# Will this change to a Trainium2 kernel pass its check?

The kernel runs 3 model parts in a row (tinystar, lstm, stablelm) on the 8 cores of one Trainium2 chip. It is written with Tile and Bass and kept as a source tree under src/, which a build step joins into one file. The check builds it, runs it in the instruction-level simulator with the race detector on, and compares the outputs with a reference. The source before the change passes.

## The change

~~~diff
--- a/src/duet.py
+++ b/src/duet.py
@@ -37,37 +37,43 @@
     def spread(self, s):
         n = heads.rotate(s, self.sl)
         heads.spread(s, self.arena, self.c, self.sl, n)
-    def warm(self, n):
-        return lambda s: cell.warm(s, self.arena, self.c, self.ls, n)
     def pieces(self):
         low, high = (0, 1), (2, 3)
         return (
-            (self.pump(1), self.second_drive, self.own_inputs(0), self.by_step(2), self.by_step(3), self.drive(1, low), self.turn(2), self.warm(4)),
-            (self.pump(1), self.own_inputs(1), self.drive(1, high), self.turn(4), self.warm(6)),
-            (self.pump(1), self.project(0), self.first_rows, self.by_step(4), self.turn(4), self.warm(6)),
-            (self.pump(1), self.by_step(5), self.own_inputs(2), self.drive(2, low), self.drive(2, high), self.statistics, self.turn(3), self.warm(4)),
-            (self.pump(1), self.turned, self.by_step(6), self.turn(4), self.warm(6)),
-            (self.pump(1), self.by_step(7), self.own_inputs(3), self.drive(3, low), self.drive(3, high), self.qkv(0), self.warm(4)),
-            (self.pump(1), self.qkv(1), self.project(1), self.turn(4), self.warm(4)),
-            (self.pump(1), self.spread, self.project(2), self.turn(4), self.warm(6)),
+            (self.pump(1), self.second_drive, self.own_inputs(0), self.by_step(2), self.by_step(3), self.drive(1, low), self.turn(1)),
+            (self.pump(1), self.own_inputs(1), self.drive(1, high), self.turn(3)),
+            (self.pump(1), self.project(0), self.first_rows, self.by_step(4), self.by_step(5), self.drive(2, low), self.turn(2)),
+            (self.pump(1), self.own_inputs(2), self.drive(2, high), self.statistics, self.by_step(6), self.by_step(7), self.turn(3)),
+            (self.pump(1), self.own_inputs(3), self.turned, self.drive(3, low), self.turn(2)),
+            (self.pump(1), self.drive(3, high), self.qkv(0)),
+            (self.pump(1), self.qkv(1), self.project(1), self.turn(1)),
+            (self.pump(1), self.qkv(2), self.project(2)),
         )
-    def run(self, x, send_outputs):
+    def sends(self):
+        ls, sl, gather = self.ls, self.sl, self.exchange.gather
+        inputs = lambda n: lambda: start.send_inputs(ls, self.exchange, n)
+        tokens = lambda n: lambda: self.outputs.tokens(self.exchange, ls, n)
+        rows = lambda i: lambda: self.outputs.rows(self.exchange, ls, i)
+        return ((inputs(4), inputs(5)), (inputs(6), inputs(7)), (lambda: gather(sl.x[:], ls.first[:]),), (tokens(0), tokens(1)),
+                (tokens(2), tokens(3), rows(0)), (tokens(4), tokens(5)), (tokens(6), tokens(7), rows(1)), (rows(2),))
+    def run(self, x, outputs):
+        self.outputs = outputs
         lanes, arena, c, ls, sl = self.lanes, self.arena, self.c, self.ls, self.sl
         start.turned(lanes, arena, c, ls, x, self.exchange)
         start.start_state(lanes, arena, c, ls)
         with Section(lanes, "wait") as s:
-            self.keys.turn(s, 4)
-        for n, pieces in enumerate(self.pieces()):
-            steps.run(lanes, arena, c, ls, n, self.exchange, pieces)
-            if n == 2:
-                self.exchange.gather(sl.x[:], ls.first[:])
+            self.keys.turn(s, 5)
+        for n, (pieces, sends) in enumerate(zip(self.pieces(), self.sends())):
+            steps.run(lanes, arena, c, ls, n, self.exchange, pieces, sends)
             if n == 3:
                 norm.power(lanes, c, sl)
         with Section(lanes, "last_rows") as s:
             self.stream.pump(s, len(self.stream.loads) - self.stream.sent)
             self.keys.turn(s, 32 - self.keys.next)
+            self.spread(s)
             self.project(3)(s)
-        send_outputs()
+        outputs.rows(self.exchange, ls, 3)
+        outputs.store(0)
         with Section(lanes, "decode") as s:
             d = attend.Decode(s, arena, c, sl)
             d.prepare()
--- a/src/lstm/cell.py
+++ b/src/lstm/cell.py
@@ -2,6 +2,10 @@
 from src.lstm.config import CELL, FORGET, FT, IN, KT, OUT, PER, PITCH, SEQS
 def gates_of(arena, i):
     return arena.bank(2 * (i % 2), 2)
+def fold(s, p):
+    both = p.w_in[:, 0:2, :]
+    s.dve.mark(s.lanes.nc.vector.tensor_tensor(both, both, p.w_in[:, FT:KT, :], Alu.add))
+    s.done(s.dve, p.w_in)
 def by_step(s, lane, p, i, t):
     src = p.xt[2 * i + t]
     view = src[:].rearrange("p r (f b) -> p f b r", f=FT)
@@ -14,8 +18,8 @@
     s.claim(s.pe, ("inputs", i), ("gates", i % 2))
     for q in quarters:
         out = gates[:, q * PITCH + steps[0] * SEQS:q * PITCH + (steps[-1] + 1) * SEQS]
-        for k in range(KT):
-            nc.tensor.matmul(out, lhsT=p.w_in[:, k, q * P:(q + 1) * P], rhs=p.xs[i][:, steps[0]:steps[-1] + 1, k % FT, :], start=i > 0 and q % 2 == 0 and k == 0, stop=False,
+        for k in range(FT):
+            nc.tensor.matmul(out, lhsT=p.w_in[:, k, q * P:(q + 1) * P], rhs=p.xs[i][:, steps[0]:steps[-1] + 1, k, :], start=i > 0 and q % 2 == 0 and k == 0, stop=False,
                              skip_group_check=True)
         last = nc.tensor.matmul(out, lhsT=p.b_in[:, q * P:(q + 1) * P], rhs=c.ones[:, 0:len(steps) * SEQS], start=False, stop=False,
                                 skip_group_check=True)
@@ -31,11 +35,6 @@
                 first = s.pe.mark(last)
     s.done(s.pe, p.w_back, arena.pairs[i % 2], at=s.pe.mark(last))
     return first, s.pe.n
-def warm(s, arena, c, p, n):
-    s.claim(s.pe, 7)
-    for _ in range(n):
-        last = s.lanes.nc.tensor.matmul(arena.bank(7), lhsT=c.ident[:], rhs=p.w_back[:, 0, :], start=True, stop=True)
-    s.done(s.pe, p.w_back, c.ident, arena.pairs[3], at=s.pe.mark(last))
 def advance(s, arena, p, i, t, ready):
     nc, gates = s.lanes.nc, gates_of(arena, i)
     view = gates.rearrange("p (q n) -> p q n", n=PITCH)[:, :, t * SEQS:(t + 1) * SEQS]
--- a/src/lstm/plan.py
+++ b/src/lstm/plan.py
@@ -15,7 +15,7 @@
         self.prod = act.take("ls_prod", [P, 2, SEQS], F32)
         self.xsend = act.take("ls_xsend", [P, STEPS, FT, PER], BF16)
         self.yt = act.take("ls_yt", [P, 2, SEQS], BF16)
-        self.y1 = act.take("ls_y1", [SEQS, STEPS, P], BF16)
+        self.y1 = [act.take(f"ls_y1{i}", [SEQS, 2, P], BF16) for i in range(4)]
         self.y0 = arena.region("act", skip=46080).take("y0", [P, FT * P], BF16)
         const = arena.region("const", skip=11 * 1024)
         self.w_own = const.take("ls_w_own", [P, KT, P], BF16)
--- a/src/lstm/project.py
+++ b/src/lstm/project.py
@@ -20,10 +20,10 @@
         last = nc.tensor.transpose(ps[:, t * P:(t + 1) * P], p.yt[:, t, :], c.ident[:])
     n = s.pe.mark(last)
     s.act.wait(s.pe, n)
-    s.give(bank, s.act, s.act.mark(nc.scalar.copy(p.y1[:, 2 * i:2 * i + 2, :].rearrange("p t u -> p (t u)"), ps)))
+    s.give(bank, s.act, s.act.mark(nc.scalar.copy(p.y1[i][:].rearrange("p t u -> p (t u)"), ps)))
     s.done(s.pe, p.w_own, p.state[i], p.yt, c.ident, arena.pairs[bank // 2])
     s.done(s.dve, p.yt, p.b_own, p.xown, arena.pairs[bank // 2])
-    s.done(s.act, p.y1, arena.pairs[bank // 2])
+    s.done(s.act, p.y1[i], arena.pairs[bank // 2])
 def first_rows(s, arena, c, p, bank):
     nc = s.lanes.nc
     ps = arena.bank16(bank)[:, 0:P]
--- a/src/lstm/start.py
+++ b/src/lstm/start.py
@@ -1,5 +1,6 @@
 from src.common.order import Section
 from src.common.types import P
+from src.lstm import cell
 from src.lstm.config import EARLY, FIRST_I, FT, KT, PER, SEQS
 def turned(lanes, arena, c, p, x, exchange):
     nc = lanes.nc
@@ -42,6 +43,7 @@
         s.act.wait(s.pe, n)
         s.act.mark(nc.scalar.copy(p.cell[0][:], ps[:, 0:SEQS]))
         s.act.mark(nc.scalar.copy(p.b_own[:], ps[:, SEQS:SEQS + 1]))
+        cell.fold(s, p)
         s.done(s.pe, *p.h0, p.c0, p.b_row, c.ident, arena.pairs[2])
         s.done(s.dve, p.h0t, arena.pairs[2])
         s.done(s.act, p.cell[0], p.b_own, arena.pairs[2])
--- a/src/lstm/steps.py
+++ b/src/lstm/steps.py
@@ -1,8 +1,6 @@
 from src.common.order import Section
 from src.lstm import cell
-from src.lstm.config import EARLY, STEPS
-from src.lstm.start import send_inputs
-def run(lanes, arena, c, p, n, exchange, pieces):
+def run(lanes, arena, c, p, n, exchange, pieces, after):
     i, t = divmod(n, 2)
     with Section(lanes, f"step{n}") as s:
         if n == 0:
@@ -22,6 +20,6 @@
         for piece in pieces:
             piece(s)
     exchange.gather(p.state[i][:, t], p.send[t][:])
-    if EARLY + n < STEPS:
-        send_inputs(p, exchange, EARLY + n)
+    for piece in after:
+        piece()
 
--- /dev/null
+++ b/src/outputs.py
@@ -0,0 +1,25 @@
+from src.common.types import BF16, P
+from src.lstm.config import SEQS, STEPS
+from src.tinystar.config import D
+PARTS = 8
+class Outputs:
+    def __init__(self, nc, outs):
+        self.nc, self.outs = nc, outs
+        self.y0 = nc.dram_tensor("y0all", [P, 8, D], BF16, addr_space="Shared")
+        self.y1 = [nc.dram_tensor(f"y1all{i}", [SEQS, 8, 2 * P], BF16, addr_space="Shared") for i in range(STEPS // 2)]
+    def buffers(self):
+        return [self.y0[:, :, :], *(t[:, :, :] for t in self.y1)]
+    def tokens(self, exchange, ls, n):
+        cols = slice(n * D // PARTS, (n + 1) * D // PARTS)
+        exchange.gather(self.y0[:, :, cols], ls.y0[:, cols])
+    def rows(self, exchange, ls, i):
+        exchange.gather(self.y1[i][:, :, :], ls.y1[i][:].rearrange("b t u -> b (t u)"))
+    def store(self, n):
+        if n == 0:
+            self.nc.sync.dma_start(out=self.outs[0].rearrange("(i c) d -> i c d", c=8), in_=self.y0[:, :, :])
+        for i, t in enumerate(self.y1):
+            for k in range(2):
+                first = (2 * i + k) * SEQS
+                rows = self.outs[1][first:first + SEQS, :].rearrange("b (r u) -> b r u", u=P)
+                self.nc.sync.dma_start(out=rows, in_=t[:, :, k * P:(k + 1) * P])
+
--- a/src/schedule.py
+++ b/src/schedule.py
@@ -3,40 +3,40 @@
 from src.common.exchange import Exchange
 from src.common.order import Lanes, Section
 from src.common.stream import Stream
-from src.common.types import BF16, P
 from src.duet import Duet
+from src.outputs import PARTS, Outputs
 from src.lstm import load as lstm_load
-from src.lstm.config import SEQS, STEPS
+from src.lstm.config import STEPS
 from src.lstm.plan import Plan as LstmPlan
 from src.stablelm import load as stablelm_load
 from src.stablelm.keys import Keys
 from src.stablelm.plan import Plan as StablelmPlan
 from src.tinystar import layers as tinystar
 from src.tinystar import load as tinystar_load
-from src.tinystar.config import D
 from src.tinystar.plan import Plan as TinystarPlan
-SENDS = 2 + STEPS + STEPS + 1 + 2 + 2 + 1
+SENDS = 2 + STEPS + STEPS + 1 + PARTS + STEPS // 2 + 2 + 1
 def all_loads(ins, c, ts, ls, sl):
     first, second = tinystar_load.loads(ins, ts, 0), tinystar_load.loads(ins, ts, 1)
-    keys = stablelm_load.cache(sl.keys, ins["stablelm_k_past"])
+    halves = stablelm_load.cache(sl.keys, ins["stablelm_k_past"], 2)
+    keys = [halves[i:i + 2] for i in range(0, len(halves), 2)]
     values = stablelm_load.cache(sl.values, ins["stablelm_v_past"], 2)
     w_q, w_k, w_v, w_o = stablelm_load.weights(ins, sl)
     slots = ts.slots.tensors
     w_back, w_in, h0a, h0b, c0, *rest = lstm_load.loads(ins, c, ls)
     start = [w_v.over(slots[6]), w_in.over(slots[0]), w_back.over(slots[1]), h0a.over(slots[0]), h0b.over(slots[1]), c0.over(slots[6]), *rest]
     wkv, w_q1, w_o1 = second[:3]
-    return [*first, *keys[:2], wkv, w_q1, w_o1, *second[3:9], w_q, w_k, *keys[2:4], *second[9:], *keys[4:7], *start, keys[7], *values, w_o]
+    return [*first, *keys[0], *keys[1], wkv, w_q1, w_o1, *second[3:9], w_q, w_k, *keys[2], *keys[3], *second[9:], *keys[4], *start,
+            *(half for pair in keys[5:] for half in pair), *values, w_o]
 def run(tc, ins, outs):
     nc = tc.nc
     arena, lanes = Arena(nc), Lanes(tc)
     ts, ls, sl = TinystarPlan(arena), LstmPlan(arena), StablelmPlan(arena)
-    y0all = nc.dram_tensor("y0all", [P, 8, D], BF16, addr_space="Shared")
-    y1all = nc.dram_tensor("y1all", [SEQS, 8, STEPS * P], BF16, addr_space="Shared")
+    outputs = Outputs(nc, outs)
     c = Consts(lanes, arena)
     stream = Stream(lanes)
     stream.add(all_loads(ins, c, ts, ls, sl))
     keys = Keys(lanes, arena, c, sl)
-    buffers = [*(t[:] for t in (*ts.kvall, *ls.xt, *ls.state, sl.x, *sl.mixall, sl.y2all)), y0all[:, :, :], y1all[:, :, :]]
+    buffers = [*(t[:] for t in (*ts.kvall, *ls.xt, *ls.state, sl.x, *sl.mixall, sl.y2all)), *outputs.buffers()]
     vectors = lanes.dma("sl_vectors")
     with Exchange(tc, SENDS, buffers) as exchange:
         def between():
@@ -45,14 +45,7 @@
         def before_last():
             with Section(lanes, "sl_columns") as s:
                 stablelm_load.columns(s, arena, c, sl, 4)
-        tinystar.run(lanes, arena, c, ts, stream, exchange, ins, between, before_last)
-        def send_outputs():
-            exchange.gather(y0all[:, :, :], ls.y0[:])
-            exchange.gather(y1all[:, :, :], ls.y1[:].rearrange("b s u -> b (s u)"))
-            nc.sync.dma_start(out=outs[0].rearrange("(i c) d -> i c d", c=8), in_=y0all[:, :, :])
-            for n in range(STEPS):
-                rows = outs[1][n * SEQS:(n + 1) * SEQS, :].rearrange("b (r u) -> b r u", u=P)
-                nc.sync.dma_start(out=rows, in_=y1all[:, :, n * P:(n + 1) * P])
-        Duet(lanes, arena, c, ls, sl, keys, stream, exchange).run(ts.x, send_outputs)
+        tinystar.run(lanes, arena, c, ts, stream, exchange, ins, between, before_last, keys)
+        Duet(lanes, arena, c, ls, sl, keys, stream, exchange).run(ts.x, outputs)
     nc.sync.dma_start(out=outs[2][:, :], in_=sl.y2all[:].rearrange("b r n -> b (r n)"))
 
--- a/src/stablelm/heads.py
+++ b/src/stablelm/heads.py
@@ -20,21 +20,18 @@
         s.give(6 + h, lane)
         s.done(lane, p.ht, p.vec, arena.pairs[3])
     s.done(s.pe, p.xn, c.ident, arena.pairs[3])
-def project(s, arena, c, p, part):
+def project(s, arena, c, p, n):
     nc = s.lanes.nc
-    s.claim(s.pe, 6 + part)
-    for n in ((0, 1), (2,))[part]:
-        ps = arena.bank(6 + part)[:, n % 2 * OWN:(n % 2 + 1) * OWN]
-        for k in range(KT):
-            nc.tensor.matmul(ps, lhsT=p.ht[:, k, :], rhs=p.w[n][:, k, :], start=n != 1 and k == 0, stop=False, skip_group_check=True)
-        bias = p.bias[:, n * OWN:(n + 1) * OWN]
-        last = nc.tensor.matmul(ps, lhsT=c.ones[:, 0:P], rhs=bias, start=False, stop=True, skip_group_check=True)
-        s.done(s.pe, p.w[n], at=s.pe.mark(last))
-    lane, do = (s.dve, nc.vector.tensor_copy) if part else (s.act, nc.scalar.copy)
-    lane.wait(s.pe, s.pe.n)
-    cols = slice(0, 2 * OWN) if part == 0 else slice(2 * OWN, 3 * OWN)
-    s.give(6 + part, lane, lane.mark(do(p.qkv[:, cols], arena.bank(6 + part)[:, 0:cols.stop - cols.start])))
-    s.done(s.pe, p.ht, p.bias, c.ones, arena.pairs[3])
+    bank, cols = 6 + n % 2, slice(n * OWN, (n + 1) * OWN)
+    s.claim(s.pe, bank)
+    ps = arena.bank(bank)[:, 0:OWN]
+    for k in range(KT):
+        nc.tensor.matmul(ps, lhsT=p.ht[:, k, :], rhs=p.w[n][:, k, :], start=k == 0, stop=False)
+    k = s.pe.mark(nc.tensor.matmul(ps, lhsT=c.ones[:, 0:P], rhs=p.bias[:, cols], start=False, stop=True))
+    lane, do = (s.dve, nc.vector.tensor_copy) if n % 2 else (s.act, nc.scalar.copy)
+    lane.wait(s.pe, k)
+    s.give(bank, lane, lane.mark(do(p.qkv[:, cols], ps)))
+    s.done(s.pe, p.ht, p.w[n], p.bias, c.ones, arena.pairs[3])
     s.done(lane, p.qkv, arena.pairs[3])
 def rotate(s, p):
     nc = s.lanes.nc
--- a/src/stablelm/keys.py
+++ b/src/stablelm/keys.py
@@ -23,6 +23,7 @@
             k = s.pe.mark(last)
             lane.wait(s.pe, k)
             self.copied[q] = (lane, lane.mark((nc.scalar.copy if lane is s.act else nc.vector.tensor_copy)(block, ps)))
+            s.give(4 + q % 2, *self.copied[q])
             s.done(s.pe, tensor, self.c.ident, self.arena.pairs[2])
             s.done(lane, tensor, self.arena.pairs[2])
         self.next += n
--- a/src/tinystar/ffn.py
+++ b/src/tinystar/ffn.py
@@ -40,7 +40,7 @@
                                                 bias=p.vec[l][:, B_UP + t:B_UP + t + 1]))
         groups.append(n)
     return groups
-def run(lanes, arena, c, p, l, stream, loads):
+def run(lanes, arena, c, p, l, cached, stream, loads):
     pairs = arena.pairs
     with Section(lanes, f"out{l}") as s:
         w_o = p.slots.take()
@@ -52,6 +52,8 @@
         s.done(s.dve, pairs[1], *p.x)
     norm.power(lanes, c, p)
     with Section(lanes, f"ffn{l}") as s:
+        if l:
+            cached.turn(s, 3, (s.act,))
         tiles = normed(s, arena, c, p, l, G_M, B_M)
         s.done(s.dve, p.mv, p.xn)
         ups = [p.slots.take() for _ in range(4)]
--- a/src/tinystar/layers.py
+++ b/src/tinystar/layers.py
@@ -1,18 +1,18 @@
 from src.tinystar import attend, ffn, project, start
 from src.tinystar.config import E, LAYERS
-def run(lanes, arena, c, p, stream, exchange, ins, between, before_last):
+def run(lanes, arena, c, p, stream, exchange, ins, between, before_last, keys):
     gap, vectors = start.run(lanes, arena, c, p, stream, ins)
     for l in range(LAYERS):
-        project.run(lanes, arena, c, p, l)
+        project.run(lanes, arena, c, p, l, keys)
         exchange.gather(p.kvall[l][:], p.kv[:])
         if l == 0:
             start.later(lanes, arena, c, p, ins, gap, vectors)
-        attend.run(lanes, arena, c, p, l, stream, (7, 10)[l])
+        attend.run(lanes, arena, c, p, l, stream, (7, 12)[l])
         if l == 0:
             start.second_vectors(lanes, arena, c, p)
             lanes.nc.gpsimd.memset(p.qt[E:E + 1, :, :], 0.0)
             between()
         else:
             before_last()
-        ffn.run(lanes, arena, c, p, l, stream, ((1, 6), (1, 14))[l])
+        ffn.run(lanes, arena, c, p, l, keys, stream, ((1, 8), (1, 12))[l])
 
--- a/src/tinystar/project.py
+++ b/src/tinystar/project.py
@@ -47,9 +47,11 @@
     s.done(s.pe, p.ht, *arena.pairs[1:])
     s.done(s.dve, p.qt, p.vec[l])
     s.done(s.act, p.qt, p.vec[l])
-def run(lanes, arena, c, p, l):
+def run(lanes, arena, c, p, l, cached):
     norm.power(lanes, c, p)
     with Section(lanes, f"project{l}") as s:
+        if l:
+            cached.turn(s, 3, (s.act,))
         tiles = normed(s, arena, c, p, l, G_A, B_A)
         s.done(s.dve, p.mv, p.xn, *p.x)
         keys_values(s, arena, p, l, tiles)
~~~

## Review

The diff moves key turns into tinystar sections, folds w_in on the vector engine, splits y1 into four tiles, and sends outputs earlier. The first question is which files src/ holds, so that ordering code can be opened.

~~~text
$ wc -l src/*
    1 src/NAME
  206 src/build.py
   38 src/common/arena.py
   33 src/common/consts.py
   17 src/common/exchange.py
   27 src/common/norm.py
   61 src/common/order.py
   42 src/common/stream.py
    6 src/common/types.py
    7 src/common/vectors.py
   94 src/duet.py
   59 src/lstm/cell.py
    8 src/lstm/config.py
   18 src/lstm/load.py
   30 src/lstm/plan.py
   35 src/lstm/project.py
   47 src/lstm/start.py
   26 src/lstm/steps.py
    9 src/main.py
   57 src/schedule.py
  123 src/stablelm/attend.py
   10 src/stablelm/config.py
   96 src/stablelm/heads.py
   28 src/stablelm/keys.py
   41 src/stablelm/load.py
   15 src/stablelm/output.py
   51 src/stablelm/plan.py
  166 src/tinystar/attend.py
   14 src/tinystar/config.py
   67 src/tinystar/ffn.py
   17 src/tinystar/layers.py
   45 src/tinystar/load.py
   13 src/tinystar/out.py
   41 src/tinystar/plan.py
   59 src/tinystar/project.py
   62 src/tinystar/start.py
 1669 total
~~~

The listing shows 36 small files, with src/common/order.py holding 61 lines of ordering code. How do Lanes, Section, mark, wait, claim, give and done order the engines, and which counts do they use?

~~~text
$ cat -n src/common/order.py | sed -n '1,61p'
1	class Lane:
2	    def __init__(self, engine, sem):
3	        self.engine, self.sem, self.n, self.seen = engine, sem, 0, {}
4	    def mark(self, inst, by=1):
5	        inst.then_inc(self.sem, by)
6	        self.n += by
7	        return self.n
8	    def wait(self, other, n):
9	        if n > self.seen.get(other, 0):
10	            self.engine.wait_ge(other.sem, n)
11	            self.seen[other] = n
12	    def wait_self(self):
13	        self.wait(self, self.n)
14	class Lanes:
15	    def __init__(self, tc):
16	        nc = tc.nc
17	        self.tc, self.nc = tc, nc
18	        self.pe = Lane(nc.tensor, tc.alloc_semaphore("lane_pe"))
19	        self.act = Lane(nc.scalar, tc.alloc_semaphore("lane_act"))
20	        self.dve = Lane(nc.vector, tc.alloc_semaphore("lane_dve"))
21	        self.pool = Lane(nc.gpsimd, tc.alloc_semaphore("lane_pool"))
22	        self.sp = Lane(nc.sync, None)
23	        self.dmas = []
24	    def dma(self, name):
25	        lane = Lane(None, self.tc.alloc_semaphore(name))
26	        self.dmas.append(lane)
27	        return lane
28	class Section:
29	    def __init__(self, lanes, name):
30	        self.lanes, self.name, self.keys, self.credits, self.arrivals = lanes, name, {}, {}, {}
31	        self.pe, self.act, self.dve, self.pool, self.sp = lanes.pe, lanes.act, lanes.dve, lanes.pool, lanes.sp
32	    def _all(self):
33	        return [self.pe, self.act, self.dve, self.pool, self.sp, *self.lanes.dmas]
34	    def __enter__(self):
35	        for lane in self._all():
36	            lane.n, lane.seen = 0, {}
37	        self.guard = self.lanes.tc.tile_critical(name=self.name, done=self.keys)
38	        self.guard.__enter__()
39	        return self
40	    def done(self, lane, *tensors, at=None):
41	        self.keys.setdefault((lane.sem, lane.n if at is None else at), []).extend(t[:] for t in tensors)
42	    def give(self, what, lane, n=None):
43	        self.credits.setdefault(what, []).append((lane, lane.n if n is None else n))
44	    def claim(self, lane, *what):
45	        for one in what:
46	            for other, n in self.credits.pop(one, ()):
47	                lane.wait(other, n)
48	    def arrived(self, lane, tensor):
49	        for dma, n in self.arrivals.get(tensor.name, ()):
50	            lane.wait(dma, n)
51	    def load(self, lane, out, in_, *tensors, engine=None):
52	        n = lane.mark((engine or self.lanes.nc.sync).dma_start(out=out, in_=in_), 16)
53	        if tensors:
54	            self.done(lane, *tensors)
55	        return n
56	    def __exit__(self, *args):
57	        if args[0] is None:
58	            for lane in self._all():
59	                if lane.n:
60	                    self.keys.setdefault((lane.sem, lane.n), [])
61	        return self.guard.__exit__(*args)
~~~

A Section is a tile_critical whose done table names the count at which each tensor is finished, and counts restart at entry. In common/stream.py, how does pump issue loads, what does it report as done, and how does it know when a slot is free?

~~~text
$ cat -n src/common/stream.py | sed -n '1,42p'
1	RING = 10
2	class Load:
3	    def __init__(self, tensor, *copies):
4	        self.tensor, self.copies, self.names = tensor, copies, [tensor.name]
5	    def over(self, *tensors):
6	        self.names += [t.name for t in tensors]
7	        return self
8	class Slots:
9	    def __init__(self, tensors):
10	        self.tensors, self.put, self.got = tensors, 0, 0
11	    def free(self, s, *tensors):
12	        s.done(s.pe, *tensors)
13	        for t in tensors:
14	            s.give(t.name, s.pe)
15	    def load(self, view):
16	        self.put += 1
17	        t = self.tensors[(self.put - 1) % len(self.tensors)]
18	        return Load(t, (t[:], view))
19	    def halves(self, low, high):
20	        load = self.load(low)
21	        half = load.tensor.shape[0] // 2
22	        return Load(load.tensor, (load.tensor[0:half], low), (load.tensor[half:], high))
23	    def take(self):
24	        self.got += 1
25	        return self.tensors[(self.got - 1) % len(self.tensors)]
26	class Stream:
27	    def __init__(self, lanes):
28	        self.lanes = lanes
29	        self.rings = [lanes.dma(f"ring{i}") for i in range(RING)]
30	        self.loads, self.sent = [], 0
31	    def add(self, loads):
32	        self.loads += loads
33	    def pump(self, s, n=1):
34	        for load in self.loads[self.sent:self.sent + n]:
35	            lane = self.rings[self.sent % RING]
36	            s.sp.wait(lane, lane.n)
37	            s.claim(s.sp, *load.names)
38	            for out, in_ in load.copies:
39	                s.load(lane, out, in_)
40	            s.done(lane, load.tensor)
41	            s.arrivals.setdefault(load.tensor.name, []).append((lane, lane.n))
42	            self.sent += 1
~~~

In stablelm/keys.py, which banks, engines and waits does one turn use, and does any claim precede the writes into bank 4 and bank 5?

~~~text
$ cat -n src/stablelm/keys.py | sed -n '1,28p'
1	from src.common.types import P
2	from src.stablelm.config import CHUNK
3	BLOCK = 4
4	class Keys:
5	    def __init__(self, lanes, arena, c, p):
6	        self.nc, self.arena, self.c, self.p = lanes.nc, arena, c, p
7	        self.next, self.section, self.copied = 0, None, {}
8	    def turn(self, s, n, lanes=None):
9	        if self.section is not s:
10	            self.section, self.copied = s, {}
11	        nc, lanes = self.nc, lanes or (s.dve, s.act)
12	        for q in range(self.next, self.next + n):
13	            at, ps = q * BLOCK % CHUNK, self.arena.bank16(4 + q % 2)
14	            tensor = self.p.keys[q * BLOCK // CHUNK]
15	            block = tensor[:, at:at + BLOCK, :].rearrange("p b n -> p (b n)")
16	            lane = lanes[q % len(lanes)]
17	            s.arrived(s.pe, tensor)
18	            s.claim(s.pe, 4 + q % 2)
19	            if q - 2 in self.copied:
20	                s.pe.wait(*self.copied[q - 2])
21	            for i in range(8):
22	                last = nc.tensor.transpose(ps[:, i * P:(i + 1) * P], block[:, i * P:(i + 1) * P], self.c.ident[:])
23	            k = s.pe.mark(last)
24	            lane.wait(s.pe, k)
25	            self.copied[q] = (lane, lane.mark((nc.scalar.copy if lane is s.act else nc.vector.tensor_copy)(block, ps)))
26	            s.done(s.pe, tensor, self.c.ident, self.arena.pairs[2])
27	            s.done(lane, tensor, self.arena.pairs[2])
28	        self.next += n
~~~

In tinystar/project.py, which banks and claims follow the point where the change inserts cached.turn, and which of those lie in banks 4 and 5?

~~~text
$ cat -n src/tinystar/project.py | sed -n '1,59p'
1	from src.common import norm
2	from src.common.order import Section
3	from src.common.types import P, Act, Alu
4	from src.tinystar.config import B_A, B_KV, B_Q, D, E, G_A, HALF, HEADS, KT, PER, ROWS, SCALE
5	def normed(s, arena, c, p, l, gain, bias):
6	    vec = p.vec[l]
7	    ready = norm.centre(s, p.xn[:, 0:HALF], p.x[0][:], p)
8	    ready = norm.centre(s, p.xn[:, HALF:D], p.x[1][:], p)
9	    tiles = []
10	    for h, lane in enumerate((s.dve, s.act)):
11	        ps = arena.bank16(6 + h)
12	        n = norm.turn(s, c, 6 + h, ps, [p.xn[:, k::KT] for k in range(3 * h, 3 * h + 3)], ready)
13	        lane.wait(s.pe, n)
14	        for i in range(3):
15	            k = 3 * h + i
16	            out = norm.scale(s, lane, p.ht[:, k, :], ps[:, i * P:(i + 1) * P], vec[:, gain + k:gain + k + 1], vec[:, bias + k:bias + k + 1])
17	            tiles.append((lane, out))
18	    return tiles
19	def chain(s, out, weights, p, tiles):
20	    for k in range(KT):
21	        s.pe.wait(*tiles[k])
22	        last = s.lanes.nc.tensor.matmul(out, lhsT=weights(k), rhs=p.ht[:, k, :], start=k == 0, stop=k == KT - 1)
23	    return s.pe.mark(last)
24	def keys_values(s, arena, p, l, tiles):
25	    out = arena.bank(0)[:, 0:P]
26	    n = chain(s, out, lambda k: p.wkv[l][:, k, :], p, tiles)
27	    s.dve.wait(s.pe, n)
28	    s.dve.mark(s.lanes.nc.vector.tensor_scalar(p.kv[:], out, p.vec[l][:, B_KV:B_KV + 1], None, Alu.add))
29	    s.done(s.dve, p.kv, arena.pairs[0])
30	    s.done(s.pe, p.wkv[l], arena.pairs[0])
31	def queries(s, arena, p, l, w, tiles):
32	    nc = s.lanes.nc
33	    for n in range(HEADS // 2):
34	        out = arena.bank(2 + n)[:, 0:P]
35	        ready = chain(s, out, lambda k: w[:, k, n * P:(n + 1) * P], p, tiles)
36	        for half, lane in enumerate((s.act, s.dve)):
37	            h, rows = 2 * n + half, slice(half * E, (half + 1) * E)
38	            dst = p.qt[0:E, h // PER, :].rearrange("p (m h i) -> p m h i", h=PER, i=ROWS)[:, :, h % PER, :]
39	            src, bias = out[rows].rearrange("p (m i) -> p m i", i=ROWS), p.vec[l][rows, B_Q + h:B_Q + h + 1]
40	            lane.wait(s.pe, ready)
41	            if half:
42	                lane.mark(nc.vector.tensor_scalar(dst, src, SCALE, bias, Alu.mult, Alu.add))
43	            else:
44	                lane.mark(nc.scalar.activation(dst, src, Act.Identity, bias=bias, scale=SCALE))
45	            s.done(lane, arena.pairs[1 + n // 2])
46	    p.slots.free(s, w)
47	    s.done(s.pe, p.ht, *arena.pairs[1:])
48	    s.done(s.dve, p.qt, p.vec[l])
49	    s.done(s.act, p.qt, p.vec[l])
50	def run(lanes, arena, c, p, l):
51	    norm.power(lanes, c, p)
52	    with Section(lanes, f"project{l}") as s:
53	        tiles = normed(s, arena, c, p, l, G_A, B_A)
54	        s.done(s.dve, p.mv, p.xn, *p.x)
55	        keys_values(s, arena, p, l, tiles)
56	        s.done(s.pe, p.xn, c.ident)
57	        queries(s, arena, p, l, p.slots.take(), tiles)
58	        s.done(s.dve, p.ht, p.rstd)
59	        s.done(s.act, p.ht)
~~~

In tinystar/ffn.py, which banks and claims follow the point where the change inserts cached.turn in the second layer, and how are loads pumped there?

~~~text
$ cat -n src/tinystar/ffn.py | sed -n '1,67p'
1	from src.common import norm
2	from src.common.order import Section
3	from src.common.types import P, Act, Alu
4	from src.tinystar.config import B_M, B_UP, D, EPS, FFN, G_M, HALF, KT
5	from src.tinystar.project import normed
6	UP_BANKS = (4, 5, 0, 1, 4, 5)
7	def residual(s, arena, c, p, l, lhs, weights, row, ready):
8	    nc, n = s.lanes.nc, 6 * len(weights)
9	    for h in range(2):
10	        cols, out = slice(h * HALF, (h + 1) * HALF), arena.bank(2 + h)[:, 0:HALF]
11	        for k in range(n):
12	            ready(k)
13	            s.arrived(s.pe, weights[k // 6])
14	            nc.tensor.matmul(out, lhsT=lhs[:, k, :], rhs=weights[k // 6][:, k % 6, cols], start=k == 0, stop=False)
15	        bias = p.rows[l][:, row + cols.start:row + cols.stop]
16	        m = s.pe.mark(nc.tensor.matmul(out, lhsT=c.ones[:, 0:P], rhs=bias, start=False, stop=True))
17	        s.dve.wait(s.pe, m)
18	        s.dve.mark(nc.vector.tensor_tensor(p.x[h][:], p.x[h][:], out, Alu.add))
19	        s.dve.wait_self()
20	        s.dve.mark(nc.vector.bn_stats(p.st[:, h, :], p.x[h][:]))
21	def up(s, arena, p, l, weights, tiles):
22	    nc, groups = s.lanes.nc, []
23	    for g, bank in enumerate(UP_BANKS):
24	        if g >= 4:
25	            s.pe.wait(s.act, groups[g - 4])
26	        for i in range(4):
27	            t = 4 * g + i
28	            w = weights[t // 6][:, :, t % 6::6]
29	            for k in range(KT):
30	                s.pe.wait(*tiles[k])
31	                last = nc.tensor.matmul(arena.bank(bank)[:, i * P:(i + 1) * P], lhsT=w[:, k, :], rhs=p.ht[:, k, :], start=k == 0, stop=k == KT - 1)
32	            if i == 3 or t % 6 == 5:
33	                n = s.pe.mark(last)
34	            if t % 6 == 5:
35	                p.slots.free(s, weights[t // 6])
36	        s.act.wait(s.pe, n)
37	        for i in range(4):
38	            t = 4 * g + i
39	            n = s.act.mark(nc.scalar.activation(p.hid[:, t, :], arena.bank(bank)[:, i * P:(i + 1) * P], Act.Gelu_apprx_tanh,
40	                                                bias=p.vec[l][:, B_UP + t:B_UP + t + 1]))
41	        groups.append(n)
42	    return groups
43	def run(lanes, arena, c, p, l, stream, loads):
44	    pairs = arena.pairs
45	    with Section(lanes, f"out{l}") as s:
46	        w_o = p.slots.take()
47	        residual(s, arena, c, p, l, p.mix, [w_o], 0, lambda k: None)
48	        p.slots.free(s, w_o)
49	        stream.pump(s, loads[0])
50	        norm.finish_stats(s, p, EPS)
51	        s.done(s.pe, p.mix, p.rows[l], c.ones, pairs[1])
52	        s.done(s.dve, pairs[1], *p.x)
53	    norm.power(lanes, c, p)
54	    with Section(lanes, f"ffn{l}") as s:
55	        tiles = normed(s, arena, c, p, l, G_M, B_M)
56	        s.done(s.dve, p.mv, p.xn)
57	        ups = [p.slots.take() for _ in range(4)]
58	        groups = up(s, arena, p, l, ups, tiles)
59	        s.done(s.pe, p.ht, p.xn, pairs[0], pairs[2], pairs[3])
60	        s.done(s.act, p.ht, p.hid, p.vec[l], pairs[0], pairs[2], pairs[3])
61	        stream.pump(s, loads[1])
62	        downs = [p.slots.take() for _ in range(4)]
63	        residual(s, arena, c, p, l, p.hid, downs, D, lambda k: s.pe.wait(s.act, groups[k // 4]))
64	        p.slots.free(s, *downs)
65	        s.done(s.pe, p.hid, p.rows[l], pairs[1], c.ident, c.ones)
66	        norm.finish_stats(s, p, EPS)
67	        s.done(s.dve, p.ht, p.vec[l], pairs[1], pairs[3], *p.x)
~~~

The inserted turns use banks 4 and 5 with act copies; up and queries wait tile by tile, and the act marks of tiles[3] to tiles[5] come after those copies. Stream.pump moves the next n entries of a fixed list (n is 1 by default), so halved keys change counts. What order does schedule.py give that list?

~~~text
$ cat -n src/schedule.py | sed -n '1,57p'
1	from src.common.arena import Arena
2	from src.common.consts import Consts
3	from src.common.exchange import Exchange
4	from src.common.order import Lanes, Section
5	from src.common.stream import Stream
6	from src.common.types import BF16, P
7	from src.duet import Duet
8	from src.lstm import load as lstm_load
9	from src.lstm.config import SEQS, STEPS
10	from src.lstm.plan import Plan as LstmPlan
11	from src.stablelm import load as stablelm_load
12	from src.stablelm.keys import Keys
13	from src.stablelm.plan import Plan as StablelmPlan
14	from src.tinystar import layers as tinystar
15	from src.tinystar import load as tinystar_load
16	from src.tinystar.config import D
17	from src.tinystar.plan import Plan as TinystarPlan
18	SENDS = 2 + STEPS + STEPS + 1 + 2 + 2 + 1
19	def all_loads(ins, c, ts, ls, sl):
20	    first, second = tinystar_load.loads(ins, ts, 0), tinystar_load.loads(ins, ts, 1)
21	    keys = stablelm_load.cache(sl.keys, ins["stablelm_k_past"])
22	    values = stablelm_load.cache(sl.values, ins["stablelm_v_past"], 2)
23	    w_q, w_k, w_v, w_o = stablelm_load.weights(ins, sl)
24	    slots = ts.slots.tensors
25	    w_back, w_in, h0a, h0b, c0, *rest = lstm_load.loads(ins, c, ls)
26	    start = [w_v.over(slots[6]), w_in.over(slots[0]), w_back.over(slots[1]), h0a.over(slots[0]), h0b.over(slots[1]), c0.over(slots[6]), *rest]
27	    wkv, w_q1, w_o1 = second[:3]
28	    return [*first, *keys[:2], wkv, w_q1, w_o1, *second[3:9], w_q, w_k, *keys[2:4], *second[9:], *keys[4:7], *start, keys[7], *values, w_o]
29	def run(tc, ins, outs):
30	    nc = tc.nc
31	    arena, lanes = Arena(nc), Lanes(tc)
32	    ts, ls, sl = TinystarPlan(arena), LstmPlan(arena), StablelmPlan(arena)
33	    y0all = nc.dram_tensor("y0all", [P, 8, D], BF16, addr_space="Shared")
34	    y1all = nc.dram_tensor("y1all", [SEQS, 8, STEPS * P], BF16, addr_space="Shared")
35	    c = Consts(lanes, arena)
36	    stream = Stream(lanes)
37	    stream.add(all_loads(ins, c, ts, ls, sl))
38	    keys = Keys(lanes, arena, c, sl)
39	    buffers = [*(t[:] for t in (*ts.kvall, *ls.xt, *ls.state, sl.x, *sl.mixall, sl.y2all)), y0all[:, :, :], y1all[:, :, :]]
40	    vectors = lanes.dma("sl_vectors")
41	    with Exchange(tc, SENDS, buffers) as exchange:
42	        def between():
43	            with Section(lanes, "sl_small") as s:
44	                stablelm_load.small(s, ins, sl, vectors)
45	        def before_last():
46	            with Section(lanes, "sl_columns") as s:
47	                stablelm_load.columns(s, arena, c, sl, 4)
48	        tinystar.run(lanes, arena, c, ts, stream, exchange, ins, between, before_last)
49	        def send_outputs():
50	            exchange.gather(y0all[:, :, :], ls.y0[:])
51	            exchange.gather(y1all[:, :, :], ls.y1[:].rearrange("b s u -> b (s u)"))
52	            nc.sync.dma_start(out=outs[0].rearrange("(i c) d -> i c d", c=8), in_=y0all[:, :, :])
53	            for n in range(STEPS):
54	                rows = outs[1][n * SEQS:(n + 1) * SEQS, :].rearrange("b (r u) -> b r u", u=P)
55	                nc.sync.dma_start(out=rows, in_=y1all[:, :, n * P:(n + 1) * P])
56	        Duet(lanes, arena, c, ls, sl, keys, stream, exchange).run(ts.x, send_outputs)
57	    nc.sync.dma_start(out=outs[2][:, :], in_=sl.y2all[:].rearrange("b r n -> b (r n)"))
~~~

How many loads does tinystar/load.py produce for each layer, and in which slot order?

~~~text
$ cat -n src/tinystar/load.py | sed -n '1,45p'
1	import concourse.bass as bass
2	from src.common.stream import Load
3	from src.common.types import P, Alu
4	from src.tinystar.config import B_A, B_KV, B_M, B_Q, B_UP, D, E, G_A, G_M, HEADS, KT, SCALE
5	def first(s, ins, c, p, lane):
6	    view = ins["tinystar_x"].rearrange("(i c) d -> i c d", c=8)[:, bass.ds(c.pid, 1), :]
7	    return s.load(lane, p.xn[:], view.rearrange("i c d -> i (c d)"), p.xn)
8	def key_value_weights(ins, p, l):
9	    view = lambda name: ins[name][l, :, :].rearrange("(p k) n -> p k n", k=KT)
10	    return Load(p.wkv[l], (p.wkv[l][:, :, 0:E], view("tinystar_w_k")), (p.wkv[l][:, :, E:P], view("tinystar_w_v")))
11	def vectors(s, ins, p, l, lane):
12	    load = lambda out, in_: s.load(lane, out, in_, engine=None if l else s.lanes.nc.scalar)
13	    for at, name in ((G_A, "g_a"), (B_A, "b_a"), (G_M, "g_m"), (B_M, "b_m")):
14	        load(p.vec16[l][:, at:at + KT], ins["tinystar_" + name][l, :].rearrange("(p k) -> p k", k=KT))
15	    load(p.vec16[l][:, B_UP:B_Q].rearrange("p (b k) -> p b k", k=KT), ins["tinystar_b_up"][l, :].rearrange("(b p k) -> p b k", p=P, k=KT))
16	    heads = ins["tinystar_b_q"][l, :].rearrange("(h e) -> h e", e=E)
17	    for h, name in enumerate(("b_k", "b_v")):
18	        cols = slice(h * E, (h + 1) * E)
19	        load(p.vrows[l][0:HEADS, cols], heads)
20	        load(p.vrows[l][HEADS:HEADS + 1, cols], ins["tinystar_" + name][l:l + 1, :])
21	    for h, name in enumerate(("b_o", "b_down")):
22	        load(p.rows[l][0:1, h * D:(h + 1) * D], ins["tinystar_" + name][l:l + 1, :])
23	    s.done(lane, p.vrows[l], p.rows[l], p.vec16[l])
24	def vector_columns(s, arena, c, p, l, bank, lane):
25	    nc = s.lanes.nc
26	    n = HEADS + 1
27	    ps = arena.bank16(bank)[:, 0:n]
28	    s.pe.wait(lane, lane.n)
29	    k = s.pe.mark(nc.tensor.transpose(ps, p.vrows[l][:], c.ident[0:n, 0:n]))
30	    s.done(s.pe, p.vrows[l])
31	    s.dve.wait(lane, lane.n)
32	    s.dve.mark(nc.vector.tensor_copy(p.vec[l][:, 0:B_Q], p.vec16[l][:]))
33	    s.dve.wait(s.pe, k)
34	    s.dve.mark(nc.vector.tensor_scalar(p.vec[l][:, B_Q:B_KV], ps[:, 0:HEADS], SCALE, None, Alu.mult))
35	    s.dve.mark(nc.vector.tensor_copy(p.vec[l][:, B_KV:B_KV + 1], ps[:, HEADS:n]))
36	    s.done(s.dve, p.vec[l], p.vec16[l])
37	def blocks(ins, p, l):
38	    view = lambda name: ins[name][l, :, :].rearrange("(p k) n -> p k n", k=KT)
39	    up = view("tinystar_w_up")
40	    down = ins["tinystar_w_down"][l, :, :].rearrange("(b p k) n -> b p k n", p=P, k=KT)
41	    w_o = ins["tinystar_w_o"][l, :, :].rearrange("(u k e) n -> u e k n", u=2, e=E)
42	    loads = [p.slots.load(view("tinystar_w_q")), p.slots.halves(w_o[0], w_o[1])]
43	    return loads + [p.slots.load(up[:, :, b * D:(b + 1) * D]) for b in range(4)] + [p.slots.load(down[b]) for b in range(4)]
44	def loads(ins, p, l):
45	    return [key_value_weights(ins, p, l), *blocks(ins, p, l)]
~~~

Which lines over the whole of src/ call pump, take slots, build or free slots, or place the arena regions that the loads land in?

~~~text
$ grep -rnE 'pump\(|slots|region\(|Slots|skip=' src
src/duet.py:12:    def pump(self, n):
src/duet.py:13:        return lambda s: self.stream.pump(s, n)
src/duet.py:45:            (self.pump(1), self.second_drive, self.own_inputs(0), self.by_step(2), self.by_step(3), self.drive(1, low), self.turn(2), self.warm(4)),
src/duet.py:46:            (self.pump(1), self.own_inputs(1), self.drive(1, high), self.turn(4), self.warm(6)),
src/duet.py:47:            (self.pump(1), self.project(0), self.first_rows, self.by_step(4), self.turn(4), self.warm(6)),
src/duet.py:48:            (self.pump(1), self.by_step(5), self.own_inputs(2), self.drive(2, low), self.drive(2, high), self.statistics, self.turn(3), self.warm(4)),
src/duet.py:49:            (self.pump(1), self.turned, self.by_step(6), self.turn(4), self.warm(6)),
src/duet.py:50:            (self.pump(1), self.by_step(7), self.own_inputs(3), self.drive(3, low), self.drive(3, high), self.qkv(0), self.warm(4)),
src/duet.py:51:            (self.pump(1), self.qkv(1), self.project(1), self.turn(4), self.warm(4)),
src/duet.py:52:            (self.pump(1), self.spread, self.project(2), self.turn(4), self.warm(6)),
src/duet.py:67:            self.stream.pump(s, len(self.stream.loads) - self.stream.sent)
src/tinystar/start.py:33:    gap = arena.region("act", skip=36 * 1024).take("gap", [P, 2 * P], F32)
src/tinystar/start.py:39:        stream.pump(s, 2)
src/tinystar/project.py:46:    p.slots.free(s, w)
src/tinystar/project.py:57:        queries(s, arena, p, l, p.slots.take(), tiles)
src/tinystar/plan.py:1:from src.common.stream import Slots
src/tinystar/plan.py:6:        act = arena.region("act")
src/tinystar/plan.py:10:        act = arena.region("act", skip=12 * 1024)
src/tinystar/plan.py:31:        const = arena.region("const", skip=2048)
src/tinystar/plan.py:33:        late = arena.region("act", skip=43904)
src/tinystar/plan.py:40:        ring = arena.region("ring")
src/tinystar/plan.py:41:        self.slots = Slots([ring.take(f"ts_w{i}", [P, 6, D], BF16) for i in range(7)])
src/tinystar/ffn.py:35:                p.slots.free(s, weights[t // 6])
src/tinystar/ffn.py:46:        w_o = p.slots.take()
src/tinystar/ffn.py:48:        p.slots.free(s, w_o)
src/tinystar/ffn.py:49:        stream.pump(s, loads[0])
src/tinystar/ffn.py:57:        ups = [p.slots.take() for _ in range(4)]
src/tinystar/ffn.py:61:        stream.pump(s, loads[1])
src/tinystar/ffn.py:62:        downs = [p.slots.take() for _ in range(4)]
src/tinystar/ffn.py:64:        p.slots.free(s, *downs)
src/tinystar/attend.py:140:        stream.pump(s, loads)
src/tinystar/load.py:42:    loads = [p.slots.load(view("tinystar_w_q")), p.slots.halves(w_o[0], w_o[1])]
src/tinystar/load.py:43:    return loads + [p.slots.load(up[:, :, b * D:(b + 1) * D]) for b in range(4)] + [p.slots.load(down[b]) for b in range(4)]
src/schedule.py:24:    slots = ts.slots.tensors
src/schedule.py:26:    start = [w_v.over(slots[6]), w_in.over(slots[0]), w_back.over(slots[1]), h0a.over(slots[0]), h0b.over(slots[1]), c0.over(slots[6]), *rest]
src/common/arena.py:31:    def region(self, name, skip=0):
src/common/stream.py:8:class Slots:
src/common/stream.py:33:    def pump(self, s, n=1):
src/common/consts.py:7:        region = arena.region("const")
src/common/consts.py:12:        scratch = arena.region("ring")
(60 lines in all)
~~~

Counts: both layers give slots 0-6 then 0-2, and 3,4,5,6,0,1,2,3,4,5; new list index 34 starts w_v, and pumps 2+7+1+8+12+1+12 = 43 end at index 42, so three rest loads must suffice. How many loads does lstm/load.py return?

~~~text
$ cat -n src/lstm/load.py | sed -n '1,18p'
1	import concourse.bass as bass
2	from src.common.stream import Load
3	from src.common.types import P
4	from src.lstm.config import GATES, HID
5	def gate_columns(pid, w, src):
6	    view = src.rearrange("(k p) (g c u) -> p g c k u", p=P, g=4, c=8)
7	    return Load(w, *((w[:, :, q * P:(q + 1) * P], view[:, g, bass.ds(pid, 1), :, :].rearrange("p c k u -> p (c k) u")) for q, g in enumerate(GATES)))
8	def own(pid, view):
9	    return view[:, bass.ds(pid, 1)]
10	def loads(ins, c, p):
11	    bias = ins["lstm_b_in"].rearrange("(o g c u) -> o g c u", o=1, g=4, c=8)
12	    b_in = Load(p.b_in, *((p.b_in[:, q * P:(q + 1) * P], bias[:, g, bass.ds(c.pid, 1), :].rearrange("o c u -> o (c u)")) for q, g in enumerate(GATES)))
13	    c0 = own(c.pid, ins["lstm_c0"].rearrange("b (c u) -> b c u", c=8)).rearrange("b c u -> b (c u)")
14	    b_row = own(c.pid, ins["lstm_b_o"].rearrange("(o c n) -> o c n", o=1, c=8)).rearrange("o c n -> o (c n)")
15	    w_own = own(c.pid, ins["lstm_w_o"].rearrange("(k p) (c u) -> p c k u", p=P, c=8)).rearrange("p c k u -> p (c k) u")
16	    h0 = [Load(t, (t[:], ins["lstm_h0"][:, i * HID // 2:(i + 1) * HID // 2])) for i, t in enumerate(p.h0)]
17	    return [gate_columns(c.pid, p.w_back, ins["lstm_w_back"]), gate_columns(c.pid, p.w_in, ins["lstm_w_in"]), *h0, Load(p.c0, (p.c0[:], c0)),
18	            Load(p.b_row, (p.b_row[:], b_row)), b_in, Load(p.w_own, (p.w_own[:], w_own))]
~~~

The rest is b_row, b_in and w_own, so index 42 ends the start loads exactly. Open: in up, the one wait written before bank 4's k=0 matmul is for tiles[0], while turn q=4 (bank 4) is copied by act and not waited for. Does common/norm.py put act before tiles[0]?

~~~text
$ cat -n src/common/norm.py | sed -n '1,27p'
1	from src.common.types import P, Act, Alu
2	def stats(s, chunks, p, eps):
3	    for i, x in enumerate(chunks):
4	        s.dve.mark(s.lanes.nc.vector.bn_stats(p.st[:, i, :], x))
5	    finish_stats(s, p, eps)
6	def finish_stats(s, p, eps):
7	    nc = s.lanes.nc
8	    s.dve.wait_self()
9	    s.dve.mark(nc.vector.bn_aggr(p.mv[:], p.st[:]))
10	    s.dve.wait_self()
11	    s.dve.mark(nc.vector.tensor_scalar(p.rstd[:], p.mv[:, 1:2], eps, None, Alu.add))
12	    s.done(s.dve, p.st, p.mv, p.rstd)
13	def power(lanes, c, p):
14	    lanes.nc.gpsimd.tensor_tensor(p.rstd[:], p.rstd[:], c.minus_half[:], Alu.pow)
15	def centre(s, out, x, p):
16	    return s.dve.mark(s.lanes.nc.vector.tensor_scalar(out, x, p.mv[:, 0:1], p.rstd[:, 0:1], Alu.subtract, Alu.mult))
17	def turn(s, c, bank, ps, tiles, ready):
18	    s.claim(s.pe, bank)
19	    s.pe.wait(s.dve, ready)
20	    for n, t in enumerate(tiles):
21	        last = s.lanes.nc.tensor.transpose(ps[:, n * P:(n + 1) * P], t, c.ident[:])
22	    return s.pe.mark(last)
23	def scale(s, lane, out, ps, gain, bias):
24	    nc = s.lanes.nc
25	    if lane is s.dve:
26	        return lane.mark(nc.vector.tensor_scalar(out, ps, gain, bias, Alu.mult, Alu.add))
27	    return lane.mark(nc.scalar.activation(out, ps, Act.Identity, bias=bias, scale=gain))
~~~

norm.centre and the first three scales run on the vector engine, so tiles[0] to tiles[2] carry no act count. What does the run report for bank 4 in section ffn1, where up's waits for k=0 to k=2 name vector-engine marks?

## Verdict

1. The change puts cached.turn(s, 3, (s.act,)) ahead of normed in project1 (q 0-2) and ffn1 (q 3-5). keys.py:13 gives banks 4 + q % 2; act copies each bank out.
2. project1 is closed: keys_values (bank 0) waits on all six tiles; tiles[3] to tiles[5] are act marks after the copies, so queries reach banks 4 and 5 later.
3. ffn1 has no such chain. Of the turns' copies, PE waits for q=3's alone (at q=5: the new give makes the claim at keys.py:18 wait, and keys.py:20 then adds nothing). UP_BANKS starts with bank 4, and ffn.py:30 waits tile by tile: tiles[0] to tiles[2] are dve marks (project.py:10, norm.py:15-26). The k=0 matmul thus overwrites bank 4 without a wait for q=4's act copy; an act wait comes only at k=3. The new give(4) has no claim in up; norm.turn claims 6 and 7. Before, no turn stood there.
4. Closed: pumps 2+7+1+8+12+1+12 = 43 cover list indices 0-42, through w_own, so fold reads loaded w_in; keys[0] to keys[4] lie in that range too.
5. Open: fold's rounding.
6. Step 3 weighs most: PE write against act read of bank 4 in ffn1, likely a PSUM race report.

Forecast: data race.

## The check

~~~text
tile_stack_tinystar_lstm_stablelm.py: 33 modules, 1501 lines
E   concourse.bass_interp.WorkerRaceCondition: Worker process crashed during simulation: 1 (exit code 1), 2 (exit code 1), 3 (exit code 1), 4 (exit code 1), 5 (exit code 1), 6 (exit code 1), 7 (exit code 1), 8 (exit code 1)
E   Worker 1 raised bass_rust.PsumBankConflict: PSUM bank conflict (core 0): PE WRITE(banks45) and the earlier Activation READ(banks45) both use PSUM bank 4, partitions 0-31, and nothing orders them: the earlier instruction is Activation instruction #127 and engine PE is only synchronized with Activation instructions through #126. Two engines may not access one 2048-byte PSUM bank within the same 32-partition quadrant at the same time, reads included and whether or not their bytes overlap (here partitions 0-127 on Activation and 0-127 on PE): the bank is one single-ported RAM per partition and the hardware does not arbitrate. On trn2 the NEFF runs to completion and NRT reports TRAINIUM_NC_ERROR_TYPE_PSUM_COLLISION (NRT_EXEC_COMPLETED_WITH_ERR, code 1004), a colliding read can return corrupted data and a colliding Activation or DVE write is mostly dropped; measured for every pairing of a PE write, an Activation read or write and a DVE read or write in one block, clean across quadrants and across banks. Order the two with a semaphore wait, or put them on different banks. (neuron-cc's s
E   Prior Instruction I-1823 : ACT TensorCopy wait:S[ring3]>=32 out=[dt.bfloat16@timed_kernel/sl_k1_192_set:[[4096, 128], [1, 1024]]] in=[dt.bfloat16@banks45_set:[[2048, 128], [1, 1024]]]  update:S[lane_act]++1 layer=timed_kernel
E   Current Instruction I-1853 :  PE Matmult wait:S[ring8]>=32 out=[dt.float32@banks45_set:[[1024, 128], [1, 128]]] in=[dt.bfloat16@timed_kernel/ts_ht_101_set:[[768, 128], [1, 128]], dt.bfloat16@timed_kernel/ts_w5_136_set:[[4608, 128], [6, 128]]] start_tensor_calc=True stop_tensor_calc=False tile_size=(128, 128) tile_position=(0, 0)  layer=timed_kernel
E   Prior READ AP: PhysicalAccessPattern(ap=[[2048, 128], [1, 1024]], offset=0, dtype=dt.bfloat16, dynamic_ap_info=None, memref='banks45', memsetref='banks45_set', shape_register=None, bass_ap=None)
E   Current WRITE AP: PhysicalAccessPattern(ap=[[1024, 128], [1, 128]], offset=0, dtype=dt.float32, dynamic_ap_info=None, memref='banks45', memsetref='banks45_set', shape_register=None, bass_ap=None)
E   Prior Instruction Traceback:
E     File "test_sim_stack_tinystar_lstm_stablelm.py", line 1161, in test_tile_stack_tinystar_lstm_stablelm
E       _rtest()
E     File "test_sim_stack_tinystar_lstm_stablelm.py", line 867, in test_tile_stack_tinystar_lstm_stablelm
E       _ret = tile_stack_tinystar_lstm_stablelm_kernel(tc, ins, outs)
E     File "src/main.py:9, in tile_stack_tinystar_lstm_stablelm_kernel
E       schedule__run(tc, ins, outs)
E     File "src/schedule.py:48, in schedule__run
E       tinystar_layers__run(lanes, arena, c, ts, stream, exchange, ins, between, before_last, keys)
E     File "src/tinystar/layers.py:17, in tinystar_layers__run
E       tinystar_ffn__run(lanes, arena, c, p, l, keys, stream, ((1, 8), (1, 12))[l])
E     File "src/tinystar/ffn.py:56, in tinystar_ffn__run
E       cached.turn(s, 3, (s.act,))
E     File "src/stablelm/keys.py:25, in turn
E       self.copied[q] = (lane, lane.mark((nc.scalar.copy if lane is s.act else nc.vector.tensor_copy)(block, ps)))
E   Current Instruction Traceback:
E     File "test_sim_stack_tinystar_lstm_stablelm.py", line 1161, in test_tile_stack_tinystar_lstm_stablelm
E       _rtest()
E     File "test_sim_stack_tinystar_lstm_stablelm.py", line 867, in test_tile_stack_tinystar_lstm_stablelm
E       _ret = tile_stack_tinystar_lstm_stablelm_kernel(tc, ins, outs)
E     File "src/main.py:9, in tile_stack_tinystar_lstm_stablelm_kernel
E       schedule__run(tc, ins, outs)
E     File "src/schedule.py:48, in schedule__run
E       tinystar_layers__run(lanes, arena, c, ts, stream, exchange, ins, between, before_last, keys)
E     File "src/tinystar/layers.py:17, in tinystar_layers__run
E       tinystar_ffn__run(lanes, arena, c, p, l, keys, stream, ((1, 8), (1, 12))[l])
E     File "src/tinystar/ffn.py:60, in tinystar_ffn__run
E       groups = tinystar_ffn__up(s, arena, p, l, ups, tiles)
E     File "src/tinystar/ffn.py:31, in tinystar_ffn__up
E       last = nc.tensor.matmul(arena.bank(bank)[:, i * common_types__P:(i + 1) * common_types__P], lhsT=w[:, k, :], rhs=p.ht[:, k, :], start=k == 0, stop=k == tinystar_config__KT - 1)
E   (The other workers' errors are in this exception's `raised`, and on stderr.)
1 failed
~~~

## Finding the cause

The run answered that nothing orders the first up matmul of bank 4 with the act copy of turn q=4: PE had waited on act only through #126. Does a claim of each bank at the head of up's group loop, which consumes the existing give, cure this?

The message names PSUM bank 4: a PE write at src/tinystar/ffn.py:31 (in up) against the Activation read at src/stablelm/keys.py:25, which writes sl_k1. The change added cached.turn(s, 3, (s.act,)) at ffn.py:56 for the second layer. It runs q=3, 4, 5 in banks 5, 4, 5. At q=5 PE waits for the copy of q=3 only; the copy of q=4 is Activation #127, and PE is synchronized through #126. UP_BANKS begins with bank 4, and up waits tile by tile: tiles[0] to tiles[2] come from the vector engine, so the k=0 matmul overwrites bank 4 before PE's first wait on a later Activation count, at tiles[3]. keys.turn now gives credits for banks 4 and 5, but up claims neither.

~~~diff
--- a/src/tinystar/ffn.py
+++ b/src/tinystar/ffn.py
@@ -21,6 +21,7 @@
 def up(s, arena, p, l, weights, tiles):
     nc, groups = s.lanes.nc, []
     for g, bank in enumerate(UP_BANKS):
+        s.claim(s.pe, bank)
         if g >= 4:
             s.pe.wait(s.act, groups[g - 4])
         for i in range(4):
~~~

The claim makes PE wait for the Activation copy of q=4 before bank 4; layer 0 has no such credits and stays as it was. The bank 4 conflict should be gone, and the check likely passes, with the split gathers and the rounding of fold as the remaining risks.

~~~text
tile_stack_tinystar_lstm_stablelm.py: 33 modules, 1502 lines
Relative error of output 0 in the simulator: 4.693e-03
Relative error of output 1 in the simulator: 4.977e-03
Relative error of output 2 in the simulator: 6.113e-03
1 passed
~~~

## Why

The change adds cached.turn(s, 3, (s.act,)) to section ffn1 in src/tinystar/ffn.py. Turns q=3, 4, 5 use banks 5, 4, 5, and act copies each out (src/stablelm/keys.py). At q=5 PE waits for the copy of q=3; nothing there waits for q=4's. Next, up starts with bank 4, and tiles[0] to tiles[2] carry vector-engine marks, so its k=0 matmul had no wait on that copy. The run raised PsumBankConflict on bank 4: Activation read #127 against a PE write synchronized through #126. With s.claim(s.pe, bank) added in up as the only further edit, the check passed, which bears this mechanism out.

In these runs, up's first write to bank 4 in ffn1 failed while q=4's act copy there was unordered with it, and held once PE claimed that copy's credit first.

Read before the verdict: src/common/order.py:1-61, src/common/stream.py:1-42, src/stablelm/keys.py:1-28, src/tinystar/project.py:1-59, src/tinystar/ffn.py:1-67, src/schedule.py:1-57, src/tinystar/load.py:1-45, src/lstm/load.py:1-18, src/common/norm.py:1-27.
